# Will this change to a Trainium2 kernel pass its check?

The kernel runs 3 model parts in a row (gemma1b, dsv2, olmo1) on the 8 cores of one Trainium2 chip. It is written with Tile and Bass and kept as a source tree under src/, which a build step joins into one file. The check builds it, runs it in the instruction-level simulator with the race detector on, and compares the outputs with a reference. The source before the change passes.

## The change

~~~diff
--- a/src/schedule.py
+++ b/src/schedule.py
@@ -80,6 +80,7 @@
     d_inputs.load_tiles(k, "w_q", 0, 4)
     out.w_o(k, 0)
     for g in range(3):
+        warm(k, 4, 5)
         out.residual(k, g, (1, 6, 7)[g], 0)
     act_tables.use(k, "gelu")
 def stream_for_dsv2(k):
@@ -189,6 +190,7 @@
     turn_keys(k, (6, 7), 5)
     d_out.send(k, 1, 1)
     finish.rows(k, 1, (2, 3))
+    warm(k, 6, 2)
     o_project.prepare(k)
     d_mlp.zero_rows(k)
 def stream_for_olmo1(k):
@@ -202,9 +204,10 @@
         for n in quads:
             d_mlp.down(k, g, n // 2, n % 2, banks[n], n % 2 == 1)
     d_out.token_scales(k, 0, 5)
+    up(0, 0), up(0, 1), up(0, 2)
+    d_out.token_scales(k, 1, 4)
     act_tables.use(k, "silu")
-    for j in range(6):
-        up(0, j)
+    up(0, 3), up(0, 4), up(0, 5)
     d_mlp.act(k, 0)
     up(1, 0)
     down(0, 0, 1, 2, 3, banks=(4, 5, 6, 7))
@@ -225,9 +228,8 @@
     up(1, 5)
     d_mlp.act(k, 1)
     act_tables.use(k, "exp")
+    up(2, 0)
     o_project.center(k, 4)
-    d_out.token_scales(k, 1, 5)
-    up(2, 0)
     down(1, 0, 1)
     for i in range(3):
         o_project.project(k, i, 5)
@@ -243,17 +245,18 @@
     up(2, 3)
     o_attend.softmax(k, 5, 6)
     d_mlp.finish(k, 1, 7)
-    rows.rows(k, 0, 7)
     up(2, 4)
     o_attend.turn_probs(k, 5, 6)
     o_attend.mix(k, 0, 96, 4)
     up(2, 5)
     act_tables.use(k, "silu")
     d_mlp.act(k, 2)
+    rows.rows(k, 0, 7)
+    down(2, 0, 1)
     o_out.w_o(k, 4)
-    down(2, 0)
+    down(2, 2)
     o_out.rows(k, 5)
-    down(2, 1, 2, 3)
+    down(2, 3)
     for name, arrival in (("y0_rows0", k.m["y0_rows", 0]), ("y0_rows1", k.m["y0_rows", 1]), ("y0_rows2", k.m["y0_rows", 2]), ("y1_all0", k.m["y1_rows", 0])):
         k.finished.output(k.sp, name, arrival)
     d_mlp.finish(k, 2, 6)
~~~

## Review

The change moves token_scales, rows.rows, up(2, 0) and down calls in src/schedule.py and adds two warm calls. Where do the moved functions live?

~~~text
$ grep -rnE 'def (warm|token_scales|rows|w_o|residual|up|down|act|finish|center|project|mix|use|prepare|zero_rows|softmax|turn_probs)\b' src
src/olmo1/project.py:4:def prepare(k):
src/olmo1/project.py:14:def center(k, bank):
src/olmo1/project.py:22:def project(k, i, bank):
src/olmo1/project.py:28:def token_scales(k, bank):
src/olmo1/attend.py:16:def softmax(k, bank, new_bank):
src/olmo1/attend.py:37:def turn_probs(k, bank, new_bank):
src/olmo1/attend.py:48:def mix(k, first, last, bank):
src/olmo1/out.py:3:def w_o(k, bank):
src/olmo1/out.py:12:def rows(k, bank):
src/gemma1b/turn_x.py:31:def token_scales(k):
src/gemma1b/finish.py:27:def rows(k, g, banks):
src/gemma1b/attend.py:13:def softmax(k, banks):
src/gemma1b/attend.py:17:def turn_probs(k, a, bank):
src/gemma1b/attend.py:26:def mix(k, bank):
src/gemma1b/qkv.py:17:def project(k, what, i):
src/gemma1b/out.py:5:def w_o(k, bank):
src/gemma1b/out.py:30:def residual(k, g, bank, y_bank):
src/schedule.py:201:    def down(g, *quads, banks=(0, 1, 2, 3)):
src/common/warm.py:2:def warm(k, n, bank):
src/common/act_tables.py:2:def use(k, name):
src/dsv2/mlp.py:11:def zero_rows(k):
src/dsv2/mlp.py:22:def act(k, g):
src/dsv2/mlp.py:32:def down(k, g, i, quad, bank, on_act):
src/dsv2/mlp.py:48:def finish(k, g, bank):
src/dsv2/rows.py:2:def rows(k, tile, bank):
src/dsv2/attend.py:12:def softmax(k, g, banks):
src/dsv2/attend.py:17:def turn_probs(k, g, h, bank):
src/dsv2/attend.py:24:def mix(k, g, h, bank):
src/dsv2/out.py:8:def w_o(k, g, bank):
src/dsv2/out.py:15:def residual(k, g, bank):
src/dsv2/out.py:36:def token_scales(k, g, bank):
~~~

The grep placed functions of these names in src/dsv2/out.py, src/dsv2/mlp.py, src/dsv2/rows.py, src/olmo1 and src/common/warm.py, among others. What does the unchanged stream in src/schedule.py do around lines 186 to 265, and which banks does each call take?

~~~text
$ cat -n src/schedule.py | sed -n '186,265p'
186	    for chunk in (3, 4, 5):
187	        o_inputs.load_keys(k, chunk, k.m["d_out", 1] if chunk == 3 else k.m["keys read", chunk - 4])
188	    d_out.residual(k, 1, 5)
189	    turn_keys(k, (6, 7), 5)
190	    d_out.send(k, 1, 1)
191	    finish.rows(k, 1, (2, 3))
192	    o_project.prepare(k)
193	    d_mlp.zero_rows(k)
194	def stream_for_olmo1(k):
195	    for i in range(3):
196	        for k0 in (0, 8):
197	            o_inputs.load_projection(k, i, k0, k0 + 8, ())
198	    o_inputs.load_values(k, 2, k.m["keys read", 2])
199	def dsv2_mlp_and_olmo1(k):
200	    up = lambda g, j: d_mlp.up_tile(k, g, j, UP[j % 2])
201	    def down(g, *quads, banks=(0, 1, 2, 3)):
202	        for n in quads:
203	            d_mlp.down(k, g, n // 2, n % 2, banks[n], n % 2 == 1)
204	    d_out.token_scales(k, 0, 5)
205	    act_tables.use(k, "silu")
206	    for j in range(6):
207	        up(0, j)
208	    d_mlp.act(k, 0)
209	    up(1, 0)
210	    down(0, 0, 1, 2, 3, banks=(4, 5, 6, 7))
211	    turn_keys(k, (4, 5), 6, 7)
212	    o_inputs.load_values(k, 3, k.m["keys read", 3])
213	    up(1, 1)
214	    turn_keys(k, (4, 5), 8, 9)
215	    up(1, 2)
216	    d_mlp.finish(k, 0, 6)
217	    o_project.send(k)
218	    finish.rows(k, 2, (4, 5))
219	    up(1, 3)
220	    turn_keys(k, (6, 7), 10, 11)
221	    for part in (0, 1):
222	        o_inputs.load_values(k, part, k.m["keys read", part + 4])
223	    o_inputs.load_wo(k, k.m["y1b", 0])
224	    up(1, 4)
225	    up(1, 5)
226	    d_mlp.act(k, 1)
227	    act_tables.use(k, "exp")
228	    o_project.center(k, 4)
229	    d_out.token_scales(k, 1, 5)
230	    up(2, 0)
231	    down(1, 0, 1)
232	    for i in range(3):
233	        o_project.project(k, i, 5)
234	    o_project.token_scales(k, 4)
235	    down(1, 2, 3)
236	    o_inputs.load_values(k, 4, k.m["y0_rows", 2].read)
237	    o_inputs.load_values(k, 5, k.m["d_y", 1].read)
238	    o_project.rotate(k, 4, 5)
239	    up(2, 1)
240	    o_attend.scores(k, 0, 96, 4)
241	    up(2, 2)
242	    o_attend.turn_scores(k, 4, 5, 6)
243	    up(2, 3)
244	    o_attend.softmax(k, 5, 6)
245	    d_mlp.finish(k, 1, 7)
246	    rows.rows(k, 0, 7)
247	    up(2, 4)
248	    o_attend.turn_probs(k, 5, 6)
249	    o_attend.mix(k, 0, 96, 4)
250	    up(2, 5)
251	    act_tables.use(k, "silu")
252	    d_mlp.act(k, 2)
253	    o_out.w_o(k, 4)
254	    down(2, 0)
255	    o_out.rows(k, 5)
256	    down(2, 1, 2, 3)
257	    for name, arrival in (("y0_rows0", k.m["y0_rows", 0]), ("y0_rows1", k.m["y0_rows", 1]), ("y0_rows2", k.m["y0_rows", 2]), ("y1_all0", k.m["y1_rows", 0])):
258	        k.finished.output(k.sp, name, arrival)
259	    d_mlp.finish(k, 2, 6)
260	    rows.rows(k, 1, 5)
261	def run(k):
262	    gemma1b_attention(k)
263	    gemma1b_out(k)
264	    stream_for_dsv2(k)
265	    gemma1b_mlp(k)
~~~

The grep placed dsv2 token_scales at src/dsv2/out.py line 36 and residual at line 15. Which tiles and banks do those functions read and write, and which waits do they carry?

~~~text
$ cat -n src/dsv2/out.py | sed -n '1,70p'
1	import concourse.bass as bass
2	from src.common.kit import ALU, F32, I32, X
3	from src.common.norms import over_tokens, squares
4	from src.common.ops import copy, mm, rsqrt, tt
5	from src.dsv2.config import YT
6	def _cols(g):
7	    return slice(128 * g, 128 * g + 128)
8	def w_o(k, g, bank):
9	    sb = k.sb
10	    k.pe.wait(k.m["d_mix", g], k.m["loaded", "d_wo"], k.banks.free[bank])
11	    for m in (0, 1):
12	        for j in range(16):
13	            k.m["d_out", g] = mm(k, k.banks.acc(bank, 128, 128, 128 * m), sb["d_wo"][:, j, 128 * m : 128 * m + 128],
14	                                 sb[f"d_mix{g}"][:, j // 2, j % 2, :], j == 0, j == 15, mark=j == 15)
15	def residual(k, g, bank):
16	    sb, dve = k.sb, k.dve
17	    shape = lambda a: a.rearrange("p (r o t) -> p r o t", r=8, o=1)
18	    dve.wait(k.m["d_out", g], k.m["gains"])
19	    for m in (0, 1):
20	        x = sb[f"yr{g}"][:, :, bass.ds((k.dve_pid * 2 + m) % YT, 1), :]
21	        a = tt(dve, shape(sb["x2"][:, m, _cols(g)]), shape(k.banks.acc(bank, 128, 128, 128 * m)), x, ALU.add)
22	    k.banks.free[bank] = k.m["x2", g] = a
23	    dve.wait(a)
24	    e = tt(dve, sb["xg_src"][:, g, 0:256].rearrange("p (m t) -> p m t", m=2), sb["x2"][:, :, _cols(g)], over_tokens(k.g["d_m"], 128), ALU.mult)
25	    k.m["xg_src", g] = e
26	    k.m["x2_sq", g] = squares(k, sb["x2"][:, :, _cols(g)], a, sb["x2_sq"][:, :, _cols(g)])
27	def send(k, g, bank):
28	    sb = k.sb
29	    k.pe.wait(k.m["x2_sq", g], k.m["ones"], k.banks.free[bank])
30	    for m in (0, 1):
31	        t = mm(k, k.banks.acc(bank, 128, 1), sb["x2_sq"][:, m, _cols(g)], sb["ones"][:, 0:1], m == 0, m == 1, mark=m == 1)
32	    k.dve.wait(t)
33	    a = k.banks.free[bank] = copy(k.dve, sb["xg_src"].bitcast(F32)[:, g, 128:129], k.banks.acc(bank, 128, 1))
34	    before = [k.m["y0b", 2]] if g else []
35	    k.m["xg", g] = k.exchange.gather(sb[f"xg{g}"].bitcast(I32)[:], sb["xg_src"].bitcast(I32)[:, g, :], "R p c -> S p R c", after=[a, k.m["xg_src", g], *before])
36	def token_scales(k, g, bank):
37	    sb = k.sb
38	    total, scale = sb.tiny(f"x2_total{g}", [128, 1], F32), sb.tiny(f"x2_scale{g}", [128, 1], F32)
39	    k.dve.wait(k.m["xg", g])
40	    parts = sb[f"xg{g}"].bitcast(F32)[:, :, 128:129].rearrange("p r c -> p c r")
41	    a = k.dve.done(k.nc.vector.tensor_reduce(out=total[:], in_=parts, axis=X, op=ALU.add))
42	    k.act.wait(a, k.m["eps"])
43	    a = rsqrt(k, scale[:], scale[:], total[:], 1.0 / 2048, sb["eps"][:])
44	    k.pe.wait(a, k.m["ident_f"], k.banks.free[bank])
45	    t = mm(k, k.banks.acc(bank, 128, 128), scale[:].to_broadcast([128, 128]), sb["ident_f"][:], True, True, mark=True)
46	    k.dve.wait(t)
47	    k.m["r2", g] = k.banks.free[bank] = copy(k.dve, sb["r2"][:, _cols(g)], k.banks.acc(bank, 128, 128))
~~~

The grep placed act, down and finish in src/dsv2/mlp.py. Which tiles, banks and engines do up, act, down and finish use, and which of them depend on the token scales?

~~~text
$ cat -n src/dsv2/mlp.py | sed -n '1,75p'
1	from src.common.kit import ACT, ALU
2	from src.common.ops import act_copy, activate, copy, mm, tt
3	from src.dsv2.config import FF, GROUPS, HIDDEN, half
4	def _product(k, g, j, w, bank):
5	    (_, n), (h, c0), h0 = GROUPS[g], half(g), HIDDEN[j][0]
6	    k.pe.wait(k.m["d_pad"], k.m[w], k.m["xg", h], k.banks.free[bank])
7	    for kt in range(16):
8	        t = mm(k, k.banks.acc(bank, 128, n), k.sb[w][:, FF * kt + h0 : FF * kt + h0 + 128], k.sb[f"xg{h}"][:, kt // 2, 128 * (kt % 2) + c0 : 128 * (kt % 2) + c0 + n],
9	               kt == 0, kt == 15, mark=kt == 15)
10	    return t
11	def zero_rows(k):
12	    for g in range(3):
13	        for rows in (slice(32, 64), slice(64, 128)):
14	            k.pool.wait(k.pool.last)
15	            k.m["d_zeros"] = k.pool.done(k.nc.gpsimd.memset(k.sb[f"d_hid{g}"][rows, 5, :], 0.0))
16	def up_tile(k, g, j, banks):
17	    sb, (c0, n), size = k.sb, GROUPS[g], HIDDEN[j][1]
18	    for w, bank, out in (("d_gate", banks[0], sb["d_a"]), ("d_up", banks[1], sb[f"d_hid{g}"])):
19	        t = _product(k, g, j, w, bank)
20	        k.dve.wait(t, k.m["r2", half(g)[0]], k.m.get("d_a free"), k.m["d_zeros"])
21	        k.m["d_ab", g] = k.banks.free[bank] = tt(k.dve, out[0:size, j, 0:n], k.banks.acc(bank, size, n), sb["r2"][0:size, c0 : c0 + n], ALU.mult)
22	def act(k, g):
23	    sb, n, size = k.sb, GROUPS[g][1], HIDDEN[-1][1]
24	    parts = ((slice(0, 128), slice(0, 5)), (slice(0, size), slice(5, 6)))
25	    k.act.wait(k.m["d_ab", g])
26	    for rows, tiles in parts:
27	        s = activate(k, sb["d_a"][rows, tiles, 0:n], sb["d_a"][rows, tiles, 0:n], ACT.Silu)
28	    k.dve.wait(s)
29	    for rows, tiles in parts:
30	        hid = sb[f"d_hid{g}"][rows, tiles, :]
31	        k.m["d_hid", g] = k.m["d_a free"] = tt(k.dve, hid, sb["d_a"][rows, tiles, 0:n], hid, ALU.mult)
32	def down(k, g, i, quad, bank, on_act):
33	    sb, n, src = k.sb, GROUPS[g][1], k.sb[f"d_y_src{g}"]
34	    y = k.banks.acc(bank, 128, 4 * n).rearrange("p (s t) -> p s t", s=4)
35	    k.pe.wait(k.m["d_down"], k.m["d_hid", g], k.banks.free[bank])
36	    for s in range(4):
37	        m = 2 * (4 * quad + s) + i
38	        for j in range(6):
39	            t = mm(k, y[:, s, :], sb["d_down"][:, j, 128 * m : 128 * m + 128], sb[f"d_hid{g}"][:, j, :], j == 0, j == 5, mark=j == 5)
40	    lane = k.act if on_act else k.dve
41	    lane.wait(t)
42	    out = src[:, 4 * quad : 4 * quad + 4, i, :]
43	    e = k.banks.free[bank] = act_copy(k, out, y) if on_act else copy(k.dve, out, y)
44	    k.m["d_y part", g, i, quad] = e
45	    if i and quad:
46	        parts = [k.m["d_y part", g, a, b] for a in (0, 1) for b in (0, 1)]
47	        k.m["d_y", g] = k.exchange.scatter(sb[f"d_y_dst{g}"][:], src[:], "R p S i t -> S p R i t", after=parts)
48	def finish(k, g, bank):
49	    sb, (c0, n) = k.sb, GROUPS[g]
50	    y = k.banks.acc(bank, 128, 2 * n)
51	    k.pe.wait(k.m["d_y", g], k.banks.free[bank])
52	    for r in range(8):
53	        t = mm(k, y, k.c["ident"], sb[f"d_y_dst{g}"][:, r, :, :], r == 0, r == 7, mark=r == 7)
54	    k.dve.wait(t)
55	    cols, y = slice(c0, c0 + n), y.rearrange("p (i t) -> p i t", i=2)
56	    k.m["y1b", g] = k.banks.free[bank] = tt(k.dve, sb["y1b"][:, :, cols], y, sb["x2"][:, :, cols], ALU.add)
~~~

The grep placed warm in src/common/warm.py at line 2. Which tiles and which bank does warm read and write?

~~~text
$ cat -n src/common/warm.py | sed -n '1,30p'
1	from src.common.ops import mm
2	def warm(k, n, bank):
3	    k.pe.wait(k.m["ones"], k.banks.free[bank])
4	    ones = k.sb["ones"][:]
5	    for _ in range(n):
6	        t = mm(k, k.banks.acc(bank, 128, 512), ones, ones.unsqueeze(1).to_broadcast([128, 4, 128]), True, True, mark=_ == n - 1)
7	    k.banks.free[bank] = t
~~~

The grep placed the moved rows function in src/dsv2/rows.py at line 2. Which bank, tiles and semaphores does rows touch, and on which engines?

~~~text
$ cat -n src/dsv2/rows.py | sed -n '1,40p'
1	from src.common.ops import copy, turn
2	def rows(k, tile, bank):
3	    sb, cols = k.sb, slice(128 * tile, 128 * tile + 128)
4	    k.pe.wait([k.m["y1b", g] for g in ((0, 1), (2,))[tile]], k.banks.free[bank])
5	    for m in (0, 1):
6	        t = turn(k, k.banks.turn(bank, 128, 128, 128 * m), sb["y1b"][:, m, cols], k.c["ident"], mark=True)
7	    k.dve.wait(t)
8	    e = k.banks.free[bank] = copy(k.dve, sb["y1_tok"][:, tile, :], k.banks.turn(bank, 128, 256))
9	    k.m["y1_rows", tile] = k.exchange.gather(sb[f"y1_all{tile}"][:], sb["y1_tok"][:, tile, :], "R p c -> S p R c", after=[e])
~~~

The reads showed that token_scales waits on xg, runs rsqrt on act, and that warm overwrites a whole bank after free[bank]. The placement of tiles in SBUF decides the memory hazards for r2, y1_tok, y1_all0, d_a and d_hid. Where in src/ is place defined?

~~~text
$ grep -rnE 'class |def (gather|scatter|acc|turn|free|wait|done|rsqrt|mm|activate|output|dma|sb|place|turn_keys)\b' src
src/olmo1/plan.py:2:def place(k):
src/gemma1b/plan.py:4:def place(k):
src/schedule.py:141:def turn_keys(k, banks, *halves):
src/common/finished.py:1:class Finished:
src/common/finished.py:6:    def output(self, lane, name, arrival):
src/common/finished.py:13:    def done(self):
src/common/kit.py:14:class Kit:
src/common/arena.py:5:class Arena:
src/common/banks.py:2:class Banks:
src/common/banks.py:7:    def acc(self, b, n, cols, first=0):
src/common/banks.py:9:    def turn(self, b, n, cols, first=0):
src/common/stream.py:4:class Stream:
src/common/lanes.py:1:class Mark:
src/common/lanes.py:4:class Lane:
src/common/lanes.py:9:    def done(self, inst):
src/common/lanes.py:14:    def wait(self, *marks):
src/common/consts.py:24:class Batch:
src/common/ops.py:2:def mm(k, out, lhsT, rhs, start, stop, mark=False):
src/common/ops.py:5:def turn(k, out, in_, ident, mark=False):
src/common/ops.py:8:def activate(k, out, in_, func, scale=1.0, bias=None, accum=None):
src/common/ops.py:21:def rsqrt(k, out, log, a, scale, eps):
src/common/exchange.py:4:class Exchange:
src/common/exchange.py:25:    def gather(self, out, in_, word, after=()):
src/common/exchange.py:27:    def scatter(self, out, in_, word, after=()):
src/dsv2/plan.py:3:def place(k):
src/build.py:43:class Module:
src/build.py:112:            self.edit(n.lineno, line.index(n.name.encode(), line.index(b"class " if isinstance(n, ast.ClassDef) else b"def ", n.col_offset) + 4), n.name, self.prefix + n.name)
src/build.py:181:    def place(name):
~~~

The grep placed the dsv2 tiles in src/dsv2/plan.py at line 3. What are all dsv2 placements with offsets, and do r2, y1_tok and y1_all0 share bytes with other tiles?

~~~text
$ cat -n src/dsv2/plan.py | sed -n '1,45p'
1	from src.common.kit import BF, F32
2	from src.dsv2.config import FF, GROUPS, PAD
3	def place(k):
4	    row = k.sb.row
5	    row("C", 0, ("d_wq", [128, 9, 384], BF), ("d_wkv", [128, 9, 192], BF), ("d_lift", [128, 4, 512], BF), ("d_wo", [128, 16, 256], BF),
6	        ("d_down", [128, 6, 2048], BF))
7	    row("C", 27264, ("d_wq_raw", [128, 16, 384], BF), ("d_wkv_raw", [128, 16, 192], BF))
8	    row("A", 0, ("d_gate", [128, 16 * FF + PAD], BF), ("d_up", [128, 16 * FF + PAD], BF))
9	    at = row("D", 43712, *((f"yr{h}", [128, 8, 11, 16], BF) for h in (0, 1)),
10	             *((f"kvT{h}", [128, 512], BF) for h in (0, 1)), *((f"kv_src{h}", [128, 64], BF) for h in (0, 1)),
11	             *((f"k_raw{h}", [128, 128], BF) for h in (0, 1)))
12	    at = row("D", at, ("qn", [128, 2, 256], BF), ("q_raw", [128, 256], BF), ("q_rot", [128, 256], BF), ("d_t1", [128, 128], F32),
13	        ("d_t2", [128, 128], F32), ("d_cosT", [128, 256], BF), ("d_sinT", [128, 256], BF), ("d_mix_src", [128, 2, 128], BF),
14	        ("k_rot", [128, 256], BF), ("kn", [128, 2, 256], BF), ("fold", [128, 384], F32))
15	    assert k.sb.at["fold"] == 58304 and at <= 60096
16	    row("D", 60096, ("x2", [128, 2, 256], F32))
17	    row("D", 0, ("lat_sq0", [128, 4, 128], BF), ("lat_r0", [128, 128], F32), ("d_prob0", [128, 2, 128], F32), ("d_probn0", [128, 2, 128], BF),
18	        ("d_probT0", [128, 2, 128], BF), ("d_v", [128, 2, 256], BF), ("d_mix0", [128, 8, 2, 128], BF))
19	    row("D", 8704, ("lat_sq1", [128, 4, 128], BF), ("lat_r1", [128, 128], F32), ("d_probn1", [128, 2, 256], BF), ("d_probT1", [128, 2, 256], BF))
20	    row("D", 13312, ("d_mix1", [128, 8, 2, 128], BF))
21	    row("D", 17408, ("xg1", [128, 8, 258], BF), ("d_prob1", [128, 2, 256], F32))
22	    row("D", 27136, ("xg0", [128, 8, 258], BF), ("xg_src", [128, 2, 258], BF))
23	    row("D", 12288, ("x2_sq", [128, 2, 256], BF))
24	    row("D", 0, ("r2", [128, 256], F32), ("d_a", [128, 6, 128], BF))
25	    row("D", 3584, ("y1_tok", [128, 2, 256], BF), *((f"d_hid{g}", [128, 6, n], BF) for g, (_, n) in enumerate(GROUPS)), ("y1b", [128, 2, 256], BF))
26	    row("D", 8704, *((f"d_y_src{g}", [128, 8, 2, n], BF) for g, (_, n) in enumerate(GROUPS)))
27	    for g, place_ in enumerate((58560, 43712, 32768)):
28	        row("D", place_, (f"d_y_dst{g}", [128, 8, 2, GROUPS[g][1]], BF))
29	    row("B", 24576, ("y1_all0", [128, 8, 256], BF), ("y1_all1", [128, 8, 256], BF))
~~~

The grep placed the olmo1 tiles in src/olmo1/plan.py at line 2. Which olmo1 tiles lie in the areas and bytes that the dsv2 MLP tiles r2, d_a, d_hid, y1_tok and y1_all0 use?

~~~text
$ cat -n src/olmo1/plan.py | sed -n '1,50p'
1	from src.common.kit import BF, F32
2	def place(k):
3	    row = k.sb.row
4	    row("B", 0, ("o_kT", [128, 96, 128], BF), ("o_w", [128, 16, 768], BF))
5	    row("B", 24576 + 8192, ("y2_all", [48, 8, 256], BF))
6	    row("C", 0, ("o_keys", [128, 4, 16, 128], BF))
7	    at = row("C", 0, ("o_v0", [128, 64, 128], BF), ("y1T", [128, 8, 2, 48], BF), ("o_c", [128, 16, 48], BF), ("o_sq", [128, 16, 48], BF),
8	             ("o_mix", [128, 8, 2, 48], BF))
9	    assert at <= 22656
10	    row("D", 36864, ("o_v1", [128, 16, 128], BF))
11	    at = row("D", 46272, ("o_v2", [128, 16, 128], BF), ("o_wo", [128, 16, 256], BF))
12	    assert at == 58560
13	    at = row("D", 40960, ("o_e", [96, 128], F32), ("o_p", [96, 128], BF), ("o_pT", [128, 96], BF), ("o_qk", [128, 4, 48], BF),
14	             ("o_vT", [128, 96], F32), ("o_q", [128, 96], BF), ("o_qxk", [128, 96], F32))
15	    assert at <= 43712
16	    row("D", 25600, ("o_cg", [128, 16, 48], BF))
17	    row("D", 31232, ("o_s", [128, 96], F32))
~~~

The plans showed y1_all0 at area B offset 24576 over o_w. The warm on bank 2 follows finish.rows(k, 1, (2, 3)). Does finish.rows in src/gemma1b/finish.py set free[2] after its last read of bank 2, and what does it send?

~~~text
$ cat -n src/gemma1b/finish.py | sed -n '1,50p'
1	from src.common.kit import ALU, F32, I32
2	from src.common.norms import squares, token_scale
3	from src.common.ops import act_copy, tt, turn
4	from src.gemma1b.config import EACH, KT
5	from src.gemma1b.mlp import total
6	from src.gemma1b.out import norm_end, norm_start, own
7	def start(k, g, bank):
8	    y, ready = total(k, g, bank)
9	    k.banks.free[bank] = norm_start(k, g, y, ready, k.g["g_m2"])
10	def y0_of(k, g):
11	    return k.sb[f"yr_src{g}"][:, 0:9, :]
12	def end(k, g, bank):
13	    sb, y = k.sb, y0_of(k, g)
14	    a = norm_end(k, g, bank)
15	    k.dve.wait(a)
16	    k.m["y0b", g] = k.m["norm free", g % 2] = tt(k.dve, y, sb[f"yg{g % 2}"][:], sb["x1"][:, :, own(g)], ALU.add)
17	    if g < 2:
18	        k.m["y0 sq", g] = squares(k, y, k.m["y0b", g], sb[f"nsq{g % 2}"][:])
19	def send(k, g, bank):
20	    sb, src = k.sb, k.sb[f"yr_src{g}"]
21	    ones = [sb["twos"][:] if kt < 7 else sb["ones"][:] for kt in range(KT)]
22	    ready = [k.m["y0 sq", g], k.m["twos"]]
23	    scale = src.bitcast(F32)[:].rearrange("p a b -> p (a b)")[:, 72:88]
24	    a = k.m["norm free", g % 2] = token_scale(k, sb[f"nsq{g % 2}"][:], ready, scale, 2048, bank, ones)
25	    k.m["yr", g] = k.exchange.gather(sb[f"yr{g}"].bitcast(I32)[:].rearrange("p r a b -> p r (a b)"), src.bitcast(I32)[:].rearrange("p a b -> p (a b)"),
26	                                      "R p f -> S p R f", after=[a, k.m["y0b", g]])
27	def rows(k, g, banks):
28	    sb, done, before = k.sb, [], k.m.get("y0 read")
29	    k.pe.wait(k.m["y0b", g])
30	    for b, k0, k1 in ((banks[0], 0, 5), (banks[1], 5, 9)):
31	        k.pe.wait(k.banks.free[b])
32	        for kt in range(k0, k1):
33	            t = turn(k, k.banks.turn(b, EACH, 128, 128 * (kt - k0)), y0_of(k, g)[:, kt, :], k.c["ident"], mark=kt == k1 - 1)
34	        k.act.wait(t, before)
35	        e = k.banks.free[b] = act_copy(k, sb["y0_tok"][:, 128 * k0 : 128 * k1], k.banks.turn(b, EACH, 128 * (k1 - k0)))
36	        done.append(e)
37	    k.m["y0_rows", g] = k.exchange.gather(k.out_rows[g][:, :, :], sb["y0_tok"][:], "R p f -> S R p f", after=done)
38	    k.m["y0 read"] = k.m["y0_rows", g].read
~~~

The center, project and token_scales functions of olmo1 sit next to the removed dsv2 token_scales. Which marks do they wait on, and did any of their accesses rest on the wait that moved?

~~~text
$ cat -n src/olmo1/project.py | sed -n '1,60p'
1	from src.common.kit import ALU, BF, F32
2	from src.common.norms import column_sums, over_tiles, over_tokens, squares
3	from src.common.ops import copy, mm, rsqrt, stt, ts, tt
4	def prepare(k):
5	    sb, dve = k.sb, k.dve
6	    temp = sb.tiny("o_rot_t", [128, 128], F32)
7	    dve.wait(k.m["consts"], k.m["gains"])
8	    a = ts(dve, temp[:], k.c["ident"], k.g["cos"], ALU.mult)
9	    dve.wait(a)
10	    k.m["o_rot"] = stt(dve, sb.tiny("o_rot", [128, 128], BF)[:], k.c["swap128"], k.g["sin"], temp[:], ALU.mult, ALU.add)
11	    k.m["ones_f"] = k.pool.done(k.nc.gpsimd.memset(sb.tiny("ones_f", [128, 1], F32)[:], 1.0))
12	def send(k):
13	    k.m["y1T"] = k.exchange.gather(k.sb["y1T"][:], k.sb["y1b"][:, :, 0:48], "R p m t -> S p R m t", after=[k.m["y1b", 0]])
14	def center(k, bank):
15	    sb, y = k.sb, k.sb["y1T"][:].rearrange("p r m t -> p (r m) t")
16	    mean, t = column_sums(k, bank, [y[:, j, :] for j in range(16)], sb["over2048"][:], [k.m["y1T"], k.m["over2048"]])
17	    k.dve.wait(k.m["y1T"], t)
18	    k.m["o_c"] = k.banks.free[bank] = tt(k.dve, sb["o_c"][:], y, over_tiles(mean, 16), ALU.subtract)
19	    k.dve.wait(k.m["o_c"])
20	    k.m["o_cg"] = tt(k.dve, sb["o_cg"][:], sb["o_c"][:], over_tokens(k.g["o_a"], 48), ALU.mult)
21	    k.m["o_sq"] = squares(k, sb["o_c"][:], k.m["o_c"], sb["o_sq"][:])
22	def project(k, i, bank):
23	    out = k.banks.acc(bank, 128, 288).rearrange("p (t b) -> p t b", t=6)
24	    k.pe.wait(k.m["o_cg"], k.m["o_w", i], k.banks.free[bank] if i == 0 else None)
25	    for part in (2 * i, 2 * i + 1):
26	        for j in range(16):
27	            k.m["o_qkv"] = mm(k, out[:, part, :], k.sb["o_w"][:, j, 128 * part : 128 * part + 128], k.sb["o_cg"][:, j, :], j == 0, j == 15, mark=j == 15)
28	def token_scales(k, bank):
29	    sb = k.sb
30	    scale = sb.tiny("o_scale", [128, 48], F32)
31	    var, t = column_sums(k, bank, [sb["o_sq"][:, j, :] for j in range(16)], sb["over2048"][:], [k.m["o_sq"]])
32	    k.act.wait(t)
33	    k.m["o_scale"] = k.banks.free[bank] = rsqrt(k, scale[:], scale[:], var, 1.0, sb["eps"][:])
34	def rotate(k, bank, qkv_bank):
35	    sb, dve = k.sb, k.dve
36	    qkv = k.banks.acc(qkv_bank, 128, 288).rearrange("p (t b) -> p t b", t=6)
37	    dve.wait(k.m["o_qkv"], k.m["o_scale"], k.m["y0_rows", 2].read)
38	    a = tt(dve, sb["o_qk"][:], qkv[:, 0:4, :], over_tiles(sb["o_scale"][:], 4), ALU.mult)
39	    k.m["o_vT"] = k.banks.free[qkv_bank] = tt(dve, sb["o_vT"][:].rearrange("p (h b) -> p h b", h=2), qkv[:, 4:6, :], over_tiles(sb["o_scale"][:], 2), ALU.mult)
40	    k.pe.wait(a, k.m["o_rot"], k.banks.free[bank])
41	    rot = k.banks.acc(bank, 128, 192)
42	    t = mm(k, rot, sb["o_rot"][:], sb["o_qk"][:].rearrange("p a b -> p (a b)"), True, True, mark=True)
43	    dve.wait(t)
44	    k.m["o_q"] = copy(dve, sb["o_q"][:], rot[:, 0:96])
45	    dve.wait(k.m["o_q"])
46	    k.m["o_qxk"] = k.banks.free[bank] = tt(dve, sb["o_qxk"][:], sb["o_q"][:], rot[:, 96:192], ALU.mult)
~~~

The moved rows call stood before up(2, 4), turn_probs and mix. Which banks, tiles, marks and exchanges do the functions of src/olmo1/attend.py use?

~~~text
$ cat -n src/olmo1/attend.py | sed -n '1,75p'
1	from src.common.kit import ACT, ALU, F32
2	from src.common.ops import activate, copy, mm, rowmax, ts, tt, turn
3	from src.olmo1.config import PAIRS, SCALE
4	def scores(k, first, last, bank):
5	    k.pe.wait(k.m["o_q"], k.m["o_kT"], k.banks.free[bank] if first == 0 else None)
6	    for pair in range(first, last):
7	        k.m["o_S"] = mm(k, k.banks.acc(bank, 128, 1, pair), k.sb["o_kT"][:, pair, :], k.sb["o_q"][:, pair : pair + 1], True, True, mark=pair == last - 1)
8	def turn_scores(k, s_bank, bank, new_bank):
9	    sb = k.sb
10	    k.dve.wait(k.m["o_S"])
11	    a = k.banks.free[s_bank] = copy(k.dve, sb["o_s"][:], k.banks.acc(s_bank, 128, PAIRS))
12	    k.pe.wait(k.m["o_qxk"], k.m["ones_f"], k.banks.free[new_bank])
13	    k.m["o_new"] = mm(k, k.banks.acc(new_bank, PAIRS, 1), sb["o_qxk"][:], sb["ones_f"][:], True, True, mark=True)
14	    k.pe.wait(a, k.m["ident_f"], k.banks.free[bank])
15	    k.m["o_s"] = turn(k, k.banks.acc(bank, PAIRS, 128), sb["o_s"][:], sb["ident_f"][:], mark=True)
16	def softmax(k, bank, new_bank):
17	    sb, dve = k.sb, k.dve
18	    s, new = k.banks.acc(bank, PAIRS, 128), k.banks.acc(new_bank, PAIRS, 1)
19	    top, e_new, total, w = (sb.tiny(f"o_{n}", [PAIRS, 1], F32) for n in ("top", "e_new", "total", "w_new"))
20	    dve.wait(k.m["o_s"], k.m["o_new"])
21	    a = rowmax(k, top[:], s)
22	    dve.wait(a)
23	    a = tt(dve, top[:], top[:], new, ALU.max)
24	    dve.wait(a)
25	    a = ts(dve, top[:], top[:], -SCALE, ALU.mult)
26	    k.act.wait(a)
27	    activate(k, sb["o_e"][:], s, ACT.Exp, scale=SCALE, bias=top[:], accum=total[:])
28	    a = activate(k, e_new[:], new, ACT.Exp, scale=SCALE, bias=top[:])
29	    k.banks.free[bank] = k.banks.free[new_bank] = a
30	    dve.wait(a)
31	    a = tt(dve, total[:], total[:], e_new[:], ALU.add)
32	    dve.wait(a)
33	    a = dve.done(k.nc.vector.reciprocal(total[:], total[:]))
34	    dve.wait(a)
35	    k.m["o_p"] = ts(dve, sb["o_p"][:], sb["o_e"][:], total[:], ALU.mult)
36	    k.m["o_w_new"] = tt(dve, w[:], e_new[:], total[:], ALU.mult)
37	def turn_probs(k, bank, new_bank):
38	    sb = k.sb
39	    k.pe.wait(k.m["o_p"], k.banks.free[bank])
40	    t = turn(k, k.banks.turn(bank, 128, PAIRS), sb["o_p"][:], k.c["ident"][0:PAIRS, 0:PAIRS], mark=True)
41	    k.dve.wait(t)
42	    k.m["o_pT"] = k.banks.free[bank] = copy(k.dve, sb["o_pT"][:], k.banks.turn(bank, 128, PAIRS))
43	    k.pe.wait(k.m["o_w_new"], k.banks.free[new_bank])
44	    w = k.banks.acc(new_bank, 128, PAIRS)
45	    t = mm(k, w, sb["o_w_new"][:].to_broadcast([PAIRS, 128]), sb["ident_f"][0:PAIRS, 0:PAIRS], True, True, mark=True)
46	    k.dve.wait(t, k.m["o_vT"], k.m["o_qxk"])
47	    k.m["o_new v"] = k.banks.free[new_bank] = tt(k.dve, sb["o_qxk"][:], sb["o_vT"][:], w, ALU.mult)
48	def mix(k, first, last, bank):
49	    sb, out = k.sb, k.banks.acc(bank, 128, PAIRS)
50	    k.pe.wait(k.m["o_pT"], k.m["o_v"], k.banks.free[bank] if first == 0 else None)
51	    for pair in range(first, last):
52	        v = sb["o_v0"][:, pair, :] if pair < 64 else sb[f"o_v{pair // 16 - 3}"][:, pair % 16, :]
53	        t = mm(k, out[:, pair : pair + 1], v, sb["o_pT"][:, pair : pair + 1], True, True, mark=pair == last - 1)
54	    if last == PAIRS:
55	        k.dve.wait(k.m["o_new v"], t)
56	        a = k.banks.free[bank] = tt(k.dve, sb["o_q"][:], out, sb["o_qxk"][:], ALU.add)
57	        k.m["o_mix"] = k.exchange.gather(sb["o_mix"][:].rearrange("p r h b -> p r (h b)"), sb["o_q"][:], "R p f -> S p R f", after=[a])
~~~

Does the changed kernel pass the check as these lines suggest?

## Verdict

1. The change adds two warm calls, runs token_scales(1) earlier on bank 4, puts up(2, 0) before center, and moves rows(0) behind act(2).
2. warm(4, 5): residual takes banks 1, 6, 7 and 0. warm(6, 2): finish.rows sets free[2] after its act_copy, warm waits on it, and up waits on the new mark.
3. Bank 4: token_scales frees it, and down(0) waits. project(0, 5) now waits on the act_copy of finish.rows(2, (4, 5)).
4. r2 columns 128 to 255 fill D 512 to 1023, over lat_sq0; d_a starts at 1024. The last PE reads of lat_sq0 likely precede, as its scales fed attention.
5. The early wait on xg1 needs sends issued earlier in program order, so no cycle.
6. Heaviest risk: y1_all0 (B 24576 to 28671) lies on o_w. finish(1) waits on d_y from each core, sent after down(1, 3), which follows project on PE. rows(0) still follows finish(1); the o_mix gather, now ahead of it, follows a PE mix behind the same wait.
7. down(2) keeps banks 0 to 3. The kernel likely passes.

Forecast: passes.

## The check

~~~text
tile_stack_gemma1b_dsv2_olmo1.py: 42 modules, 1580 lines
Relative error of output 0 in the simulator: 4.993e-03
Relative error of output 1 in the simulator: 6.617e-03
Relative error of output 2 in the simulator: 7.546e-03
1 passed
~~~

## What the pass rests on

The check passed with relative errors near 5.0e-03 to 7.5e-03. The new warm(6, 2) writes bank 2 right after finish.rows lets act read it, so the free[2] wait in src/common/warm.py weighs most. Which calls of warm exist in src/, and is the one on bank 2 single?

~~~text
$ grep -rnE 'warm\(|finish\.rows\(' src
src/schedule.py:31:    warm(k, 12, 7)
src/schedule.py:78:    warm(k, 8, 5)
src/schedule.py:83:        warm(k, 4, 5)
src/schedule.py:156:    finish.rows(k, 0, (3, 4))
src/schedule.py:192:    finish.rows(k, 1, (2, 3))
src/schedule.py:193:    warm(k, 6, 2)
src/schedule.py:221:    finish.rows(k, 2, (4, 5))
src/common/warm.py:2:def warm(k, n, bank):
~~~

The turn_keys calls before the new warm may bear on the order of PE and act as well. Does turn_half in src/olmo1/keys.py make PE wait on an act mark that is later than the act_copy of finish.rows(1)?

~~~text
$ cat -n src/olmo1/keys.py | sed -n '1,20p'
1	from src.common.ops import act_copy, copy, turn
2	from src.olmo1.config import CHUNK, PLACES
3	def turn_half(k, chunk, part, bank, on_act):
4	    sb = k.sb
5	    k.pe.wait(k.m["keys", chunk], k.banks.free[bank])
6	    for i in range(8):
7	        t = turn(k, k.banks.turn(bank, 128, 128, 128 * i), sb["o_keys"][:, chunk % PLACES, 8 * part + i, :], k.c["ident"], mark=i == 7)
8	    k.m["keys read", chunk] = t
9	    pair = CHUNK * chunk + 8 * part
10	    out, src = sb["o_kT"][:, pair : pair + 8, :].rearrange("p a s -> p (a s)"), k.banks.turn(bank, 128, 1024)
11	    lane = k.act if on_act else k.dve
12	    lane.wait(t, k.m["kT free"])
13	    e = k.banks.free[bank] = act_copy(k, out, src) if on_act else copy(k.dve, out, src)
14	    k.m.setdefault("o_kT", []).append(e)
~~~

The kind of a likely failure depends on the race detector's view of PSUM. Which lines in lib/concourse raise RaceCondition, and do they speak of accesses without an order between engines?

~~~text
$ grep -rnE 'RaceCondition|potentially conflicting|race_detect' lib/concourse
(library or docs, not printed)
~~~

The grep shows line 193 as the one warm on bank 2. In turn_half PE waits on free[bank] before it writes, and a copy on act sets an act mark, but the stream lists the last turn_keys before the new warm, turn_keys(k, (6, 7), 5), ahead of finish.rows(k, 1, (2, 3)). The grep of lib/concourse pointed to lib/concourse/race_detector.pyi, lines 41 to 54. What counts as RaceCondition and PsumBankConflict there?

~~~text
$ cat -n lib/concourse/race_detector.pyi | sed -n '1,75p'
(library or docs, not printed)
~~~

The stub showed that RaceCondition has the subclass PsumBankConflict, one case of which is two engines that use the same PSUM bank in the same group of 32 partitions without an order between them. That fits act reading bank 2 while PE writes it. Does the kernel fail when warm on bank 2 alone loses its wait on free[2]?

The wait on free[2] in warm orders the new warm(k, 6, 2) after the act_copy that reads bank 2 in finish.rows(k, 1, (2, 3)). PE next turns tiles into bank 3, whose free mark comes from an earlier act_copy in turn_half, so no other PE wait read so far reaches that copy. Without the wait PE writes the whole of bank 2 while act may still read its turned rows. The kernel should fail as a data race on bank 2, between the matmul of warm and the act_copy.

~~~diff
--- a/src/common/warm.py
+++ b/src/common/warm.py
@@ -1,6 +1,6 @@
 from src.common.ops import mm
 def warm(k, n, bank):
-    k.pe.wait(k.m["ones"], k.banks.free[bank])
+    k.pe.wait(k.m["ones"], None if bank == 2 else k.banks.free[bank])
     ones = k.sb["ones"][:]
     for _ in range(n):
         t = mm(k, k.banks.acc(bank, 128, 512), ones, ones.unsqueeze(1).to_broadcast([128, 4, 128]), True, True, mark=_ == n - 1)
~~~

The check should fail with a data race: the race detector likely raises RaceCondition or its subclass PsumBankConflict, naming bank2, with the PE matmul of src/common/warm.py against the act copy of finish.rows.

~~~text
tile_stack_gemma1b_dsv2_olmo1.py: 42 modules, 1580 lines
E   concourse.bass_interp.WorkerRaceCondition: Worker process crashed during simulation: 1 (exit code 1), 2 (exit code 1), 3 (exit code 1), 4 (exit code 1), 5 (exit code 1), 6 (exit code 1), 7 (exit code 1), 8 (exit code 1)
E   Worker 1 raised bass_rust.PsumBankConflict: PSUM bank conflict (core 0): Activation READ(bank2) and the earlier PE WRITE(bank2) both use PSUM bank 2, partitions 0-31, and nothing orders them: the earlier instruction is PE instruction #1233 and engine Activation is only synchronized with PE instructions through #1226. Two engines may not access one 2048-byte PSUM bank within the same 32-partition quadrant at the same time, reads included and whether or not their bytes overlap (here partitions 0-127 on PE and 0-15 on Activation): the bank is one single-ported RAM per partition and the hardware does not arbitrate. On trn2 the NEFF runs to completion and NRT reports TRAINIUM_NC_ERROR_TYPE_PSUM_COLLISION (NRT_EXEC_COMPLETED_WITH_ERR, code 1004), a colliding read can return corrupted data and a colliding Activation or DVE write is mostly dropped; measured for every pairing of a PE write, an Activation read or write and a DVE read or write in one block, clean across quadrants and across banks. Order the two with a semaphore wait, or put them on different banks. (neuron-cc's scheduler fe
E   Prior Instruction I-2526 :  PE Matmult out=[dt.float32@bank2_set:[[512, 128], [1, 512]]] in=[dt.bfloat16@timed_kernel/ones_251_set:[[128, 128], [0, 4], [1, 128]], dt.bfloat16@timed_kernel/ones_251_set:[[128, 128], [1, 128]]] start_tensor_calc=True stop_tensor_calc=True tile_size=(128, 128) tile_position=(0, 0)  layer=timed_kernel
E   Current Instruction I-2515 : ACT Activation wait:S[read11]>=16 out=[dt.bfloat16@timed_kernel/y0_tok_140_set:[[1152, 16], [1, 640]]] in=[dt.bfloat16@bank2_set:[[1024, 16], [1, 640]], 0, 1, 0] func=ActivationFunctionType.Copy  update:S[lane_act]++1 layer=timed_kernel
E   Prior WRITE AP: PhysicalAccessPattern(ap=[[512, 128], [1, 512]], offset=0, dtype=dt.float32, dynamic_ap_info=None, memref='bank2', memsetref='bank2_set', shape_register=None, bass_ap=None)
E   Current READ AP: PhysicalAccessPattern(ap=[[1024, 16], [1, 640]], offset=0, dtype=dt.bfloat16, dynamic_ap_info=None, memref='bank2', memsetref='bank2_set', shape_register=None, bass_ap=None)
E   Prior Instruction Traceback:
E     File "test_sim_stack_gemma1b_dsv2_olmo1.py", line 1161, in test_tile_stack_gemma1b_dsv2_olmo1
E       _rtest()
E     File "test_sim_stack_gemma1b_dsv2_olmo1.py", line 867, in test_tile_stack_gemma1b_dsv2_olmo1
E       _ret = tile_stack_gemma1b_dsv2_olmo1_kernel(tc, ins, outs)
E     File "src/main.py:25, in tile_stack_gemma1b_dsv2_olmo1_kernel
E       schedule__run(k)
E     File "src/schedule.py:270, in schedule__run
E       schedule__dsv2_attention(k)
E     File "src/schedule.py:193, in schedule__dsv2_attention
E       common_warm__warm(k, 6, 2)
E     File "src/common/warm.py:6, in common_warm__warm
E       t = common_ops__mm(k, k.banks.acc(bank, 128, 512), ones, ones.unsqueeze(1).to_broadcast([128, 4, 128]), True, True, mark=_ == n - 1)
E     File "src/common/ops.py:3, in common_ops__mm
E       inst = k.nc.tensor.matmul(out, lhsT=lhsT, rhs=rhs, start=start, stop=stop)
E   Current Instruction Traceback:
E     File "test_sim_stack_gemma1b_dsv2_olmo1.py", line 1161, in test_tile_stack_gemma1b_dsv2_olmo1
E       _rtest()
E     File "test_sim_stack_gemma1b_dsv2_olmo1.py", line 867, in test_tile_stack_gemma1b_dsv2_olmo1
E       _ret = tile_stack_gemma1b_dsv2_olmo1_kernel(tc, ins, outs)
E     File "src/main.py:25, in tile_stack_gemma1b_dsv2_olmo1_kernel
E       schedule__run(k)
E     File "src/schedule.py:270, in schedule__run
E       schedule__dsv2_attention(k)
E     File "src/schedule.py:192, in schedule__dsv2_attention
E       gemma1b_finish__rows(k, 1, (2, 3))
E     File "src/gemma1b/finish.py:35, in gemma1b_finish__rows
E       e = k.banks.free[b] = common_ops__act_copy(k, sb["y0_tok"][:, 128 * k0 : 128 * k1], k.banks.turn(b, gemma1b_config__EACH, 128 * (k1 - k0)))
E     File "src/common/ops.py:12, in common_ops__act_copy
E       return common_ops__activate(k, out, in_, common_kit__ACT.Copy, scale=scale)
E     File "src/common/ops.py:10, in common_ops__activate
E       return k.act.done(k.nc.scalar.activation(out, in_, func, scale=scale, accum_out=accum, **kw))
E   (The other workers' errors are in this exception's `raised`, and on stderr.)
1 failed
~~~

## Why

The change adds warm(k, 6, 2) at src/schedule.py line 193, directly after finish.rows(k, 1, (2, 3)), whose first act_copy reads bank 2 into y0_tok on Activation. In src/common/warm.py, PE waits on free[2], the lane_act mark of that copy, before its matmuls write the whole bank. The changed kernel passed. With that wait dropped for bank 2, worker 1 raised PsumBankConflict between a matmul of warm and this act_copy, with nothing ordering the two. The runs do not isolate the other edits: the earlier token_scales(k, 1, 4), the later rows.rows(k, 0, 7), the moved up and down calls and warm(k, 4, 5). Here PE's next write to bank 2 after this act_copy in program order held where a PE wait covered the copy first, and failed where warm skipped it.

Read before the verdict: src/schedule.py:186-265, src/dsv2/out.py:1-70, src/dsv2/mlp.py:1-75, src/common/warm.py:1-30, src/dsv2/rows.py:1-40, src/dsv2/plan.py:1-45, src/olmo1/plan.py:1-50, src/gemma1b/finish.py:1-50, src/olmo1/project.py:1-60, src/olmo1/attend.py:1-75.
